# Will this change to a Trainium2 kernel pass its check?

The kernel runs 3 model parts in a row (vitl, musicgen, llama1b) on the 8 cores of one Trainium2 chip. It is written with Tile and Bass and kept as a source tree under src/, which a build step joins into one file. The check builds it, runs it in the instruction-level simulator with the race detector on, and compares the outputs with a reference. The source before the change passes.

## The change

~~~diff
--- a/src/common/arena.py
+++ b/src/common/arena.py
@@ -31,10 +31,10 @@
 _work, _top = _ends(_w, WORK)
 PLAN |= _work
 PLAN["vitl_entry"] = PLAN["llama_down"]
-PLAN["vitl_rows"] = (PLAN["llama_down"][0] + 6 * KB, PLAN["llama_down"][0] + 14 * KB)
+PLAN["vitl_y"] = PLAN["mg_ck"]
+PLAN["vitl_rows"] = (PLAN["vitl_wq"][0], PLAN["vitl_wo"][1])
 PLAN["mg_rows"] = (PLAN["mg_wq"][0], PLAN["mg_wo"][1])
 PLAN["llama_hid"] = (PLAN["vitl_up"][0], PLAN["vitl_down"][1])
-PLAN["llama_diag"] = (PLAN["vitl_wq"][0], PLAN["vitl_wk"][1])
 assert BASE + _top <= END, BASE + _top - END
 class Arena:
     def __init__(self, nc):
--- a/src/common/consts.py
+++ b/src/common/consts.py
@@ -82,8 +82,9 @@
     with k.section("table") as s:
         s.act(k.nc.scalar.activation(out=k.consts.dummy[:, 1:2], in_=k.consts.dummy[:, 0:1], func=func))
         s.rest(k.consts.dummy)
-def warm(k, rows, bank, n):
-    with k.section("warm") as s:
+def fill(k, n, bank, rows=None):
+    rows = k.filler if rows is None else rows
+    with k.section("fill") as s:
         for _ in range(n):
             ins = k.nc.tensor.matmul(k.banks[bank][:], lhsT=k.consts.ident[:], rhs=rows, start=True, stop=True)
         s.pe(ins)
--- a/src/common/stream.py
+++ b/src/common/stream.py
@@ -1,10 +1,10 @@
 RING = 24
-SMALL, LARGE = 2048, 4096
+RUN = 512
 class Stream:
     def __init__(self, core):
         self.core, self.next = core, 0
         self.ring = [core.tc.alloc_semaphore(f"load{i}") for i in range(RING)]
-    def pump(self, loads, name, piece=SMALL, behind=(), together=False):
+    def pump(self, loads, name, behind=(), together=False):
         nc, tc = self.core.nc, self.core.tc
         if behind:
             with self.core.section(f"{name}_behind") as s:
@@ -17,25 +17,18 @@
                 sem, raised = self.ring[self.next % RING], 0
                 self.next += 1
                 for tensor, source in group:
-                    for dst, src in pieces(tensor, source, piece):
+                    for dst, src in in_runs(tensor, source):
                         nc.sync.dma_start(out=dst, in_=src).then_inc(sem, 16)
                         raised += 16
                 done[(sem, raised)] = [t[:] for t in self.core.tensors_of(*(tensor for tensor, _ in group))]
 def behind_own(w):
     return w.rearrange("(q p e) c -> p q (e c)", q=4, e=2)
-def pieces(tensor, src, piece):
+def in_runs(tensor, src):
     dst = tensor[:]
     if len(dst.shape) == 3 and dst.shape[1] == 2 * src.shape[1]:
         dst = dst.rearrange("p (q e) c -> p q (e c)", e=2)
-    shape = dst.shape
-    cols = min(piece, shape[-1])
-    if len(shape) == 2:
-        for at in range(0, shape[1], cols):
-            yield dst[:, at : at + cols], src[:, at : at + cols]
-        return
-    rows = piece // cols
-    for j in range(0, shape[1], rows):
-        end = min(j + rows, shape[1])
-        for at in range(0, shape[2], cols):
-            yield dst[:, j:end, at : at + cols], src[:, j:end, at : at + cols]
+    if len(dst.shape) == 2:
+        return [(dst, src)]
+    cols = dst.shape[2]
+    return [(dst[:, :, at : at + RUN], src[:, :, at : at + RUN]) for at in range(0, cols, RUN)] if cols > RUN else [(dst, src)]
 
--- a/src/llama1b/merge.py
+++ b/src/llama1b/merge.py
@@ -1,10 +1,10 @@
-from src.common.ops import A, F, LEFT, RIGHT
+from src.common.ops import F, LEFT, RIGHT
 def diagonals(k, p):
     with k.section("llama_diag") as s:
         for a in (0, 1):
             for j in range(8):
-                s.dve(k.nc.vector.tensor_scalar(out=p.diag[:, a, j, :], in0=k.consts.ident[:], scalar1=k.gains[f"g{a}"][:, j : j + 1], scalar2=None, op0=A.mult))
-        s.until(s.dve, p.diag, k.consts.ident, k.gains.wide)
+                s.act(k.nc.scalar.activation(out=p.diag[:, a, j, :], in_=k.consts.ident[:], func=F.Copy, scale=k.first[f"g{a}"][:, j : j + 1]))
+        s.until(s.act, p.diag, k.consts.ident, k.first.wide)
 def merge(k, p, units, banks):
     nc = k.nc
     with k.section("llama_merge") as s:
--- a/src/llama1b/plan.py
+++ b/src/llama1b/plan.py
@@ -5,9 +5,9 @@
     def __init__(self, k):
         a, ins = k.arena, k.ins
         self.ins = {n.removeprefix("llama1b_"): ins[n] for n in ins if n.startswith("llama1b_")}
-        pieces = lambda n, shape, at=0: [a.place(f"llama_{n}", f"llama_{n}{i}", shape, BF16, at=8192 * ((i + at) % 4)) for i in range(4)]
+        pieces = lambda n, shape: [a.place(f"llama_{n}", f"llama_{n}{i}", shape, BF16, at=8192 * i) for i in range(4)]
         self.gate, self.up = pieces("gate", [128, 4, 1024]), pieces("up", [128, 4, 1024])
-        self.down = pieces("down", [128, 2, 2048], 2)
+        self.down = pieces("down", [128, 2, 2048])
         hid = lambda name, shape, dtype=BF16: a.place("llama_hid", f"l_{name}", shape, dtype)
         many = lambda n, name, *spec: [hid(f"{name}{i}", *spec) for i in range(n)]
         self.hidT = many(4, "hidT", [128, 2, ROWS])
@@ -16,7 +16,7 @@
         self.odd = hid("odd", [128, ROWS])
         self.square, self.root = hid("square", [128, 8, ROWS]), hid("root", [ROWS, 2], F32)
         self.parts, self.scale = hid("parts", [ROWS, 2, ROWS]), hid("scale", [128, ROWS], F32)
-        self.diag = a.place("llama_diag", "l_diag", [128, 2, 8, 128], BF16)
+        self.diag = a.place("all", "l_diag", [128, 2, 8, 128], BF16, at=0)
         self.xT = a.place("hT", "l_xT", [128, 8, 8, 12], BF16, at=0)
         w = k.half[0]
         self.send, self.recv = w.send, w.recv
--- a/src/musicgen/prepare.py
+++ b/src/musicgen/prepare.py
@@ -22,8 +22,8 @@
         s.dve(nc.vector.memset(p.zero[:], 0.0))
         s.until(s.pe, p.memT, p.ck, p.cv)
         s.until(s.dve, p.kT, p.v, p.zero, bank)
-def products(p):
-    return [([p.wq, p.wk, p.wv], "b_a", p.bias, None)], [([p.cq], "b_c", p.cbias, None), ([p.up], "b_m", p.ubias, None)]
+def products(p, name):
+    return {"attn": [([p.wq, p.wk, p.wv], "b_a", p.bias, None)], "cross": [([p.cq], "b_c", p.cbias, None)], "mlp": [([p.up], "b_m", p.ubias, None)]}[name]
 def scale(k, p, name, gain, tiles=range(8)):
     fold.scale(k, f"mg_scale_{name}", [getattr(p, name)], gain, tiles)
 
--- a/src/schedule.py
+++ b/src/schedule.py
@@ -33,18 +33,19 @@
     k.stream = Stream(k)
     k.half = [Half(k, h) for h in (0, 1)]
     v, m, l = VitlPlan(k), MgPlan(k), LlamaPlan(k)
-    k.first, k.gains = Gains(k, "first", v.first), Gains(k, "gains", [*v.gains, *m.gains, *l.gains])
+    k.first, k.gains = Gains(k, "first", [*v.first, *l.gains]), Gains(k, "gains", [*v.gains, *m.gains])
+    k.filler = m.wo[:, 0:512]
     k.x = Exchange(k, [l.xT, *l.all, *(t for w in k.half for t in (*w.recv, w.hT, w.rows, w.rows1))])
     with tc.manual_schedule(engines={E.Activation, E.DVE, E.Pool, E.SP}):
         stages(k, v, m, l, outs)
     k.x.close()
 def stages(k, v, m, l, outs):
-    loads, merging = l.loads(), llama_merge.Merging(k, l)
-    enter(k, v, m)
-    out = vitl(k, v, m, l, loads, merging)
-    musicgen(k, v, m, l, loads, merging, out)
-    llama1b(k, m, l, loads, merging, outs, v.y[1])
-def enter(k, v, m):
+    merging = llama_merge.Merging(k, l)
+    enter(k, v, m, l)
+    out = vitl(k, v, m, l, merging)
+    musicgen(k, v, m, l, merging, out)
+    llama1b(k, m, l, merging, outs)
+def enter(k, v, m, l):
     x, (first, second) = k.x, k.half
     vitl_enter.load(k, v)
     k.first.load(k.nc.scalar)
@@ -52,41 +53,43 @@
     vitl_enter.load_biases(k, v)
     consts.build(k)
     mine, (early, _, _) = v.loads(), m.loads()
-    k.stream.pump(mine[:3], "vitl_load", LARGE)
+    k.stream.pump(mine[:3], "vitl_load")
     consts.preload(k, F.Exp)
     vitl_enter.scales(k, v)
     k.first.spread(7)
     for w in k.half:
         vitl_enter.leave(k, v, w.h)
         x.normed(w)
+    llama_merge.diagonals(k, l)
     consts.rest(k)
     v.cols.spread(6)
-    consts.warm(k, v.wk[:, 0:4, :], 1, 7)
+    consts.fill(k, 9, 1, v.wk[:, 0:4, :])
     vitl_enter.heads(k, v, 0)
     k.stream.pump(k.gains.loads(), "gain_load", behind=[first.hT])
-    k.stream.pump(mine[3:], "vitl_load3", LARGE)
-    k.stream.pump(early, "mg_load", LARGE)
+    k.stream.pump(mine[3:], "vitl_load3")
+    k.stream.pump(early[:7], "mg_load")
     vitl_enter.heads(k, v, 1)
-def vitl(k, v, m, l, loads, merging):
+def vitl(k, v, m, l, merging):
     x, (first, second) = k.x, k.half
     own = [vitl_own.attention(k, v, h) for h in (0, 1)]
     out = [vitl_own.result(k, v, h) for h in (0, 1)]
-    attn_products, other_products = mg_prepare.products(m)
-    _, up, down = m.loads()
+    loads, (early, _, _) = l.loads(), m.loads()
     vitl_attn.peaks(k, v, 0)
+    consts.fill(k, 8, 4, v.wk[:, 0:4, :])
     vitl_attn.divide(k, v, 0)
     vitl_attn.turn(k, v, 0)
     k.gains.spread(4)
     vitl_attn.weigh(k, v, 0)
     vitl_attn.project(k, v, 0)
     x.scatter_half(first)
+    vitl_attn.peaks(k, v, 1)
     own[0].open()
-    vitl_attn.peaks(k, v, 1)
     fold.products(k, "vitl_fold", [vitl_mlp.products(v)], 3)
+    consts.fill(k, 4, 2)
     vitl_attn.divide(k, v, 1)
     vitl_attn.turn(k, v, 1, (0,))
     own[0].sums()
-    k.stream.pump(up, "mg_load1", behind=[first.recv[1]])
+    k.stream.pump([*early[7:], *loads[0:1]], "llama_load0", behind=[first.recv[1]])
     vitl_attn.turn(k, v, 1, (1,))
     own[0].scales()
     fold.biases(k, "vitl_fold_out", [vitl_mlp.products(v)], 3)
@@ -100,52 +103,56 @@
     own[0].low()
     vitl_mlp.scale(k, v)
     consts.preload(k, F.Sigmoid)
-    fold.products(k, "mg_fold", attn_products, 3)
-    fold.biases(k, "mg_fold_out", attn_products, 3)
+    fold.products(k, "mg_fold", mg_prepare.products(m, "attn"), 3)
+    fold.biases(k, "mg_fold_out", mg_prepare.products(m, "attn"), 3)
     own[1].open()
+    consts.fill(k, 6, 2)
     vitl_mlp.up(k, v, 0, (0, 1, 2))
-    k.stream.pump(loads[0:2], "llama_load0", behind=[first.hT])
+    k.stream.pump(loads[1:3], "llama_load1", behind=[first.hT])
     own[1].sums()
     vitl_mlp.up(k, v, 0, (3,))
     own[1].scales()
     own[1].normalize()
-    vitl_mlp.down(k, v, 0)
+    mg_prepare.scale(k, m, "wq", "g_a")
+    vitl_mlp.down(k, v, 0, (0,))
+    mg_prepare.scale(k, m, "wk", "g_a", range(4))
+    vitl_mlp.down(k, v, 0, (1,))
     x.scatter_half(first)
     own[1].leave()
     x.normed(second)
     own[1].low()
     out[0].open()
-    llama_merge.diagonals(k, l)
-    fold.products(k, "mg_fold1", other_products, 3)
-    fold.biases(k, "mg_fold1_out", other_products, 3)
+    mg_prepare.source_flip(k, m)
+    mg_prepare.scale(k, m, "wk", "g_a", range(4, 8))
+    merging.some(1, 0)
+    mg_prepare.source(k, m)
+    mg_prepare.scale(k, m, "wv", "g_a", range(4))
     out[0].sums()
+    k.stream.pump(loads[3:4], "llama_load3", behind=[first.recv[1]])
+    consts.fill(k, 3, 3)
     out[0].scales()
-    k.stream.pump(loads[2:3], "llama_load2", behind=[first.recv[1]])
     vitl_mlp.up(k, v, 1, (0,))
     out[0].normalize()
     vitl_mlp.up(k, v, 1, (1,))
     out[0].leave()
     x.normed(first)
+    mg_prepare.scale(k, m, "wv", "g_a", range(4, 8))
     vitl_mlp.up(k, v, 1, (2, 3))
-    mg_prepare.scale(k, m, "wq", "g_a")
     vitl_mlp.down(k, v, 1)
     x.scatter_half(second)
-    mg_prepare.scale(k, m, "wk", "g_a")
-    mg_prepare.scale(k, m, "wv", "g_a")
     consts.preload(k, F.Exp)
-    merging.some(2, 0)
-    out[1].open()
     return out[1]
-def musicgen(k, v, m, l, loads, merging, out):
+def musicgen(k, v, m, l, merging, out):
     x, (first, second) = k.x, k.half
     own = [mg_own.attention(k, h, v.y[h]) for h in (0, 1)]
     cross = [mg_own.cross(k, h) for h in (0, 1)]
     result = mg_own.result(k, 0)
-    _, _, down = m.loads()
+    loads, (_, up, down) = l.loads(), m.loads()
     mg_attn.heads(k, m, 0)
-    k.stream.pump(loads[3:5], "llama_load3", behind=[first.hT])
+    k.stream.pump(loads[4:6], "llama_load4", behind=[first.hT])
+    out.open()
     mg_attn.peaks(k, m, 0)
-    mg_prepare.source_flip(k, m)
+    merging.some(2, 1)
     mg_attn.divide(k, m, 0)
     out.sums()
     mg_attn.turn(k, m, 0)
@@ -153,15 +160,17 @@
     mg_attn.weigh(k, m, 0)
     mg_attn.project(k, m, 0)
     x.scatter_half(first)
+    own[0].open()
+    merging.some(3, 0)
     out.normalize()
     out.leave()
     x.normed(second)
-    own[0].open()
-    mg_prepare.source(k, m)
-    merging.some(4, 0)
+    fold.products(k, "mg_fold_c", mg_prepare.products(m, "cross"), 3)
+    fold.biases(k, "mg_fold_c_out", mg_prepare.products(m, "cross"), 3)
     mg_prepare.scale(k, m, "cq", "g_c")
     own[0].sums()
-    k.stream.pump(loads[5:6], "llama_load5", behind=[first.recv[1]])
+    k.stream.pump(loads[6:7], "llama_load6", behind=[first.recv[1]])
+    consts.fill(k, 3, 3)
     own[0].scales()
     mg_attn.heads(k, m, 1, ("qk",))
     own[0].normalize()
@@ -170,10 +179,12 @@
     mg_attn.heads(k, m, 1, ("v",))
     own[0].low()
     mg_attn.peaks(k, m, 1)
-    merging.some(2, 0)
+    merging.some(4, 0)
     mg_attn.divide(k, m, 1)
     mg_cross.query(k, m, 0)
-    k.stream.pump(loads[6:8], "llama_load6", behind=[first.hT])
+    k.stream.pump([*up, *loads[7:8]], "llama_load7", behind=[first.hT])
+    k.pool_after(first.hT)
+    seen = x.gather(6, v.y[0], first.rows, hold=True)
     mg_attn.turn(k, m, 1)
     mg_cross.peaks(k, m, 0)
     mg_attn.weigh(k, m, 1)
@@ -184,91 +195,91 @@
     mg_cross.weigh(k, m, 0)
     mg_cross.project(k, m, 0)
     x.scatter_half(first)
+    cross[0].open()
+    merging.some(3, 0)
+    fold.products(k, "mg_fold_m", mg_prepare.products(m, "mlp"), 3)
+    fold.biases(k, "mg_fold_m_out", mg_prepare.products(m, "mlp"), 3)
+    mg_prepare.scale(k, m, "up", "g_m")
     own[1].open()
+    cross[0].sums()
+    k.stream.pump(down, "mg_load2", behind=[first.recv[1]])
     own[1].sums()
-    cross[0].open()
+    cross[0].scales()
     own[1].scales()
-    merging.some(4, 0)
+    cross[0].normalize()
+    cross[0].leave()
+    x.normed(first)
     own[1].normalize()
     own[1].leave()
     x.normed(second)
+    cross[0].low()
     own[1].low()
-    cross[0].sums()
-    k.stream.pump(down, "mg_load2", behind=[first.recv[1]])
-    cross[0].scales()
-    mg_prepare.scale(k, m, "up", "g_m", range(2))
-    cross[0].normalize()
-    cross[0].leave()
-    x.normed(first)
-    cross[0].low()
+    merging.some(4, 0)
+    consts.preload(k, F.Gelu_apprx_tanh)
+    consts.fill(k, 4, 3)
+    mg_mlp.up(k, m, 0)
+    k.stream.pump(loads[8:10], "llama_load8", behind=[first.hT])
+    seen()
     mg_cross.query(k, m, 1)
-    mg_prepare.scale(k, m, "up", "g_m", range(2, 8))
+    mg_mlp.down(k, m, 0)
+    x.scatter_half(first)
+    k.pool_after(first.recv[1])
+    x.gather(7, v.y[1], second.rows)
+    result.open()
+    consts.preload(k, F.Exp)
     mg_cross.peaks(k, m, 1)
-    merging.some(2, 0)
-    mg_cross.divide(k, m, 1)
-    consts.preload(k, F.Gelu_apprx_tanh)
-    mg_mlp.up(k, m, 0, (0, 1))
-    k.stream.pump(loads[8:10], "llama_load8", behind=[first.hT])
-    mg_cross.turn(k, m, 1)
-    mg_mlp.up(k, m, 0, (2, 3))
-    mg_cross.weigh(k, m, 1)
-    k.pool_after(first.hT)
-    seen = x.gather(6, v.y[0], first.rows, hold=True)
-    mg_mlp.down(k, m, 0, (0,))
-    mg_cross.project(k, m, 1)
-    mg_mlp.down(k, m, 0, (1,))
-    seen()
-    x.scatter_half(first)
-    x.scatter_half(second)
-    result.open()
-    merging.some(6, 0)
-    cross[1].open()
+    merging.some(5, 0)
     result.sums()
     llama_rows.leave(k, l)
     x.gather(4, l.odd, l.xT)
-    cross[1].sums()
-    merging.some(4, 1)
-    cross[1].scales()
-    cross[1].normalize()
-    cross[1].leave()
-    x.normed(second)
-    cross[1].low()
-    merging.some(4, 0)
-def llama1b(k, m, l, loads, merging, outs, y):
-    x, (first, second) = k.x, k.half
-    result = mg_own.result(k, 1)
+    mg_cross.divide(k, m, 1)
+    mg_cross.turn(k, m, 1)
+    merging.some(6, 0)
+    mg_cross.weigh(k, m, 1)
+    mg_cross.project(k, m, 1)
+    x.scatter_half(second)
+    cross[1].open()
+def llama1b(k, m, l, merging, outs):
+    x, (first, second) = k.x, k.half
+    loads, cross, result = l.loads(), mg_own.cross(k, 1), mg_own.result(k, 1)
     llama_gate.gate(k, l, 0)
+    k.stream.pump(loads[10:12], "llama_load10", behind=[l.xT])
     llama_rows.scale(k, l)
     llama_gate.gate(k, l, 1)
+    cross.sums()
     merging.some(len(merging.units), 1)
     llama_gate.gate(k, l, 2)
+    cross.scales()
+    cross.normalize()
     llama_gate.gate(k, l, 3)
+    cross.leave()
+    x.normed(second)
+    consts.preload(k, F.Silu)
     for g in range(4):
         llama_gate.hidden(k, l, g)
-    k.pool_after(l.xT)
-    x.gather(7, y, second.rows)
+    cross.low()
+    consts.preload(k, F.Gelu_apprx_tanh)
     x.gather(6, first.top, first.rows1)
     for w in k.half:
         store_half(k, outs[0], w.h, w.rows)
-    store_half(k, outs[1], 0, first.rows1)
-    k.stream.pump(loads[10:12], "llama_load10")
-    mg_mlp.up(k, m, 1)
     for c in (0, 1):
         llama_down.down(k, l, c, (0, 1, 2, 3))
     x.scatter(0, l.send[0], l.recv[0])
+    mg_mlp.up(k, m, 1)
+    store_half(k, outs[1], 0, first.rows1)
+    llama_down.down(k, l, 2, (0, 1, 2, 3))
     mg_mlp.down(k, m, 1)
     x.scatter_half(second)
-    result.open()
-    llama_down.down(k, l, 2, (0, 1, 2, 3))
     llama_down.own(k, l, 0)
-    x.gather(6, l.y[0], l.all[0])
+    x.gather(4, l.y[0], l.all[0])
     llama_down.down(k, l, 3, (0, 1, 2, 3))
     x.scatter(1, l.send[1], l.recv[1])
     store(k.nc.sync, outs[2][:, 0:1024], l.all[0], 12)
+    result.open()
     result.sums()
     x.gather(5, second.top, second.rows1)
     llama_down.own(k, l, 1)
-    x.gather(7, l.y[1], l.all[1])
+    x.gather(0, l.y[1], l.all[1])
     store_half(k, outs[1], 1, second.rows1)
     store(k.nc.scalar, outs[2][:, 1024:2048], l.all[1], 12)
 
--- a/src/vitl/plan.py
+++ b/src/vitl/plan.py
@@ -11,7 +11,7 @@
         self.up = a.place("vitl_up", "vitl_up", [128, 8, 512], BF16)
         self.down = a.place("vitl_down", "vitl_down", [128, 4, 1024], BF16)
         entry = lambda name, shape, dtype=BF16: a.place("vitl_entry", name, shape, dtype)
-        self.y = [entry(f"vitl_y{h}", [128, 256]) for h in (0, 1)]
+        self.y = [a.place("vitl_y", f"vitl_y{h}", [128, 256], BF16) for h in (0, 1)]
         self.xown = [entry(f"xown{h}", [96, 256]) for h in (0, 1)]
         self.scaled = [entry(f"xscaled{h}", [128, 192], F32) for h in (0, 1)]
         self.b_o, self.b_down = (a.place("const", f"vitl_{n}", [4, 256], BF16) for n in ("b_o", "b_down"))
~~~

## Review

The change moves vitl_y onto mg_ck, moves vitl_rows, puts l_diag at the start of "all", rewrites the load pieces and reorders many stages. Which files exist in src/, so that the deciding code can be opened?

~~~text
$ wc -l src/*
    1 src/NAME
    1 src/__init__.py
  206 src/build.py
    1 src/common/__init__.py
   51 src/common/arena.py
   12 src/common/banks.py
   90 src/common/consts.py
   54 src/common/core.py
   26 src/common/exchange.py
   32 src/common/fold.py
   66 src/common/mix.py
   11 src/common/mlp.py
    7 src/common/norm.py
   22 src/common/ops.py
   82 src/common/owner.py
   32 src/common/project.py
   41 src/common/softmax.py
   40 src/common/stream.py
   58 src/common/vectors.py
   28 src/common/work.py
    1 src/llama1b/__init__.py
    3 src/llama1b/config.py
   31 src/llama1b/down.py
   21 src/llama1b/gate.py
   28 src/llama1b/merge.py
   35 src/llama1b/plan.py
   32 src/llama1b/rows.py
   16 src/main.py
    1 src/musicgen/__init__.py
   22 src/musicgen/attn.py
    1 src/musicgen/config.py
   25 src/musicgen/cross.py
   16 src/musicgen/mlp.py
    7 src/musicgen/own.py
   27 src/musicgen/plan.py
   28 src/musicgen/prepare.py
  273 src/schedule.py
    1 src/vitl/__init__.py
   16 src/vitl/attn.py
    1 src/vitl/config.py
   59 src/vitl/enter.py
   30 src/vitl/mlp.py
    7 src/vitl/own.py
   29 src/vitl/plan.py
 1571 total
~~~

How does src/common/arena.py compute the regions in PLAN, and which names share bytes?

~~~text
$ cat -n src/common/arena.py | sed -n '1,75p'
1	from src.common.ops import BF16, F32
2	SIZE = {BF16: 2, F32: 4}
3	BASE, END = 16512, 229344
4	KB = 1024
5	WEIGHTS = {
6	    "vitl_wq": 2 * KB, "vitl_wk": 2 * KB, "vitl_wv": 2 * KB, "vitl_wo": 2 * KB,
7	    "vitl_up": 8 * KB, "vitl_down": 8 * KB,
8	    "mg_wq": 2 * KB, "mg_wk": 2 * KB, "mg_wv": 2 * KB, "mg_wo": 2 * KB,
9	    "mg_cq": 2 * KB, "mg_ck": 1536, "mg_cv": 1536, "mg_co": 2 * KB,
10	    "mg_up": 8 * KB, "mg_down": 8 * KB,
11	    "llama_gate": 32 * KB, "llama_up": 32 * KB, "llama_down": 32 * KB,
12	}
13	WORK = {
14	    "all": 2 * 4 * KB,
15	    "hT": 2 * 3 * KB,
16	    "send": 4 * 2 * KB,
17	    "recv": 4 * 2 * KB,
18	    "probs": 4 * 1536,
19	    "flipT": 4 * 1536,
20	    "heads": 3840,
21	    "own": 2 * 2 * KB,
22	    "const": 7 * KB,
23	}
24	def _ends(start, sizes):
25	    out = {}
26	    for name, size in sizes.items():
27	        out[name] = (start, start + size)
28	        start += size
29	    return out, start
30	PLAN, _w = _ends(0, WEIGHTS)
31	_work, _top = _ends(_w, WORK)
32	PLAN |= _work
33	PLAN["vitl_entry"] = PLAN["llama_down"]
34	PLAN["vitl_rows"] = (PLAN["llama_down"][0] + 6 * KB, PLAN["llama_down"][0] + 14 * KB)
35	PLAN["mg_rows"] = (PLAN["mg_wq"][0], PLAN["mg_wo"][1])
36	PLAN["llama_hid"] = (PLAN["vitl_up"][0], PLAN["vitl_down"][1])
37	PLAN["llama_diag"] = (PLAN["vitl_wq"][0], PLAN["vitl_wk"][1])
38	assert BASE + _top <= END, BASE + _top - END
39	class Arena:
40	    def __init__(self, nc):
41	        self.nc, self.used = nc, {}
42	    def place(self, region, name, shape, dtype, at=None):
43	        lo, hi = PLAN[region]
44	        size = SIZE[dtype]
45	        for n in shape[1:]:
46	            size *= n
47	        if at is None:
48	            at = self.used.get(region, 0)
49	            self.used[region] = at + (size + 31) // 32 * 32
50	        assert lo + at + size <= hi, (region, name, at, size, hi - lo)
51	        return self.nc.alloc_sbuf_tensor_at(name, list(shape), dtype, offset=BASE + lo + at)
~~~

arena.py lines 30 to 51 place each region by fixed offsets, with vitl_entry over llama_down. Open hazards: vitl_y over mg_ck, vitl_rows over the vitl weights, l_diag in "all", reordered banks. Where does src/llama1b/plan.py place gate, up, down, hid, diag and xT, and in which order does loads yield the pieces?

~~~text
$ cat -n src/llama1b/plan.py | sed -n '1,35p'
1	from src.common.ops import BF16, F32
2	from src.common.stream import behind_own
3	from src.llama1b.config import ROWS
4	class Plan:
5	    def __init__(self, k):
6	        a, ins = k.arena, k.ins
7	        self.ins = {n.removeprefix("llama1b_"): ins[n] for n in ins if n.startswith("llama1b_")}
8	        pieces = lambda n, shape, at=0: [a.place(f"llama_{n}", f"llama_{n}{i}", shape, BF16, at=8192 * ((i + at) % 4)) for i in range(4)]
9	        self.gate, self.up = pieces("gate", [128, 4, 1024]), pieces("up", [128, 4, 1024])
10	        self.down = pieces("down", [128, 2, 2048], 2)
11	        hid = lambda name, shape, dtype=BF16: a.place("llama_hid", f"l_{name}", shape, dtype)
12	        many = lambda n, name, *spec: [hid(f"{name}{i}", *spec) for i in range(n)]
13	        self.hidT = many(4, "hidT", [128, 2, ROWS])
14	        self.g, self.u, self.act = (many(2, name, [128, 2, ROWS], F32) for name in ("g", "u", "act"))
15	        self.y = many(2, "y", [128, 256])
16	        self.odd = hid("odd", [128, ROWS])
17	        self.square, self.root = hid("square", [128, 8, ROWS]), hid("root", [ROWS, 2], F32)
18	        self.parts, self.scale = hid("parts", [ROWS, 2, ROWS]), hid("scale", [128, ROWS], F32)
19	        self.diag = a.place("llama_diag", "l_diag", [128, 2, 8, 128], BF16)
20	        self.xT = a.place("hT", "l_xT", [128, 8, 8, 12], BF16, at=0)
21	        w = k.half[0]
22	        self.send, self.recv = w.send, w.recv
23	        self.all = [a.place("all", f"l_all{q}", [128, 8, 256], BF16) for q in (0, 1)]
24	        g = self.ins["g_m"]
25	        self.gains = [("g0", g[0:1024]), ("g1", g[1024:2048])]
26	    def wide(self, name):
27	        w = self.ins[name]
28	        for half in (0, 1):
29	            rows = behind_own(w[1024 * half : 1024 * half + 1024, :])
30	            for q in (0, 2):
31	                yield rows[:, q : q + 2, :]
32	    def loads(self):
33	        rows = self.ins["w_down"][:, :].rearrange("(m p) e -> p m e", p=128)
34	        gate, up = (list(zip(t, self.wide(n))) for t, n in ((self.gate, "w_gate"), (self.up, "w_up")))
35	        return [w[i] for t in (0, 1) for w in (gate, up) for i in (t, t + 2)] + [(t, rows[:, 2 * i : 2 * i + 2, :]) for i, t in enumerate(self.down)]
~~~

The regions and the plan show y (1024 bytes) now over mg_ck, vitl_rows over vitl_wq to vitl_wo, l_diag (4096 bytes) over l_all0, and llama down0 now at entry offset 0. How do sections in src/common/core.py release tensors?

~~~text
$ cat -n src/common/core.py | sed -n '1,54p'
1	from concourse import mybir
2	from src.common.arena import Arena
3	from src.common.banks import Banks
4	ENGINES = ("pe", "act", "dve", "pool", "sp")
5	SETS = 8
6	class Count:
7	    def __init__(self, sem):
8	        self.sem, self.n = sem, 0
9	    def __call__(self, ins, by=1):
10	        ins.then_inc(self.sem, by)
11	        self.n += by
12	        return self.n
13	class Section:
14	    def __init__(self, core, name):
15	        self.core, self.name, self.done, self.last = core, name, {}, []
16	        turn = core.turn % SETS
17	        core.turn += 1
18	        self.counts = self.pe, self.act, self.dve, self.pool, self.sp = [Count(s) for s in core.sets[turn]]
19	    def __enter__(self):
20	        self.guard = self.core.tc.tile_critical(name=self.name, done=self.done)
21	        self.guard.__enter__()
22	        return self
23	    def ends(self, count, *tensors):
24	        self.done.setdefault((count.sem, count.n), []).extend(t[:] for t in tensors)
25	    def until(self, count, *tensors):
26	        self.last.append((count, tensors))
27	    def rest(self, *tensors):
28	        self.last += [(count, tensors) for count in self.counts]
29	    def __exit__(self, *exc):
30	        for count, tensors in [*self.last, *((count, ()) for count in self.counts)]:
31	            if count.n:
32	                self.done.setdefault((count.sem, count.n), []).extend(t[:] for t in tensors)
33	        return self.guard.__exit__(*exc)
34	class Core:
35	    def __init__(self, tc, ins, outs):
36	        self.tc, self.nc, self.ins, self.outs = tc, tc.nc, ins, outs
37	        self.arena, self.banks = Arena(tc.nc), Banks(tc.nc)
38	        self.sets = [[tc.alloc_semaphore(f"s{i}_{e}") for e in ENGINES] for i in range(SETS)]
39	        self.turn = 0
40	    def section(self, name):
41	        return Section(self, name)
42	    def half_banks(self, h):
43	        return [self.banks.of(h, 1, i) for i in (0, 1)]
44	    def pool_after(self, tensor):
45	        g = self.nc.gpsimd
46	        with self.section("pool_after") as s:
47	            g.keepalive_nop([g.lower_ap(tensor[:])])
48	            s.pool(g.nop())
49	            s.until(s.pool, tensor)
50	    def tensors_of(self, *views, but=()):
51	        found = {v.tensor.name: v.tensor for v in (x[:] for x in views)}
52	        for t in but:
53	            found.pop(t[:].tensor.name, None)
54	        return list(found.values())
~~~

core.py showed sections releasing tensors by count. Which banks, which engines and which tensors do the steps in src/common/owner.py use, and in which step is y written?

~~~text
$ cat -n src/common/owner.py | sed -n '1,80p'
1	from src.common.ops import A, F, QUAD, quarter
2	COLS = slice(0, 256)
3	def both(k, w):
4	    return [(k.consts.ident[:], w.top[:]), (k.consts.ident[:], w.low[:])]
5	class Own:
6	    def __init__(self, k, name, w, parts, out, norm=True):
7	        self.k, self.name, self.w, self.parts, self.out, self.norm = k, name, w, parts, out, norm
8	        self.bank, self.side = (k.banks.of(w.h, 0, i) for i in (0, 1))
9	    def section(self, step):
10	        return self.k.section(f"{self.name}_{step}")
11	    def open(self):
12	        k, c = self.k, self.k.consts
13	        with self.section("open") as s:
14	            for i, (lhsT, rows) in enumerate(self.parts):
15	                ins = k.nc.tensor.matmul(self.bank[:, COLS], lhsT=lhsT, rhs=rows, start=i == 0, stop=False)
16	            if self.norm:
17	                ins = k.nc.tensor.matmul(self.side[:, 0:2], lhsT=c.unit[:], rhs=c.eps[:, 0:2], start=True, stop=False)
18	            s.pe(ins)
19	            s.until(s.pe, self.bank, *k.tensors_of(*(x for pair in self.parts for x in pair)), *([self.side, c.unit, c.eps] if self.norm else []))
20	    def sums(self):
21	        k, nc, w, m, bank = self.k, self.k.nc, self.w, self.w.moments, self.bank
22	        with self.section("sums") as s:
23	            for t in (0, 1):
24	                for q in range(4):
25	                    ins = nc.tensor.matmul(bank[QUAD * q : QUAD * q + QUAD, COLS], lhsT=k.consts.sel[:, t, :], rhs=w.recv[t][:, quarter(q)],
26	                                           start=False, stop=t == 1)
27	            free = s.pe.sem, s.pe(ins)
28	            if self.norm:
29	                dve = s.dve
30	                nc.vector.wait_ge(*free)
31	                n = dve(nc.vector.bn_stats(out=m.raw[:, 0, :], in_=bank[:, COLS]))
32	                free = dve.sem, n
33	                nc.vector.wait_ge(dve.sem, n)
34	                n = dve(nc.vector.bn_aggr(out=m.mv[:], in_=m.raw[:, 0, :]))
35	                nc.vector.wait_ge(dve.sem, n)
36	                dve(nc.vector.scalar_tensor_tensor(out=m.mv[:, 1:2], in0=m.mv[:, 0:1], scalar=m.mv[:, 0:1], in1=m.mv[:, 1:2], op0=A.mult, op1=A.add))
37	                s.until(dve, m.raw, m.mv)
38	            nc.scalar.wait_ge(*free)
39	            s.act(nc.scalar.activation(out=self.out[:], in_=bank[:, COLS], func=F.Copy))
40	            s.until(s.act, self.out, bank)
41	            s.until(s.pe, *w.recv, k.consts.sel)
42	    def scales(self):
43	        k, nc, m, side = self.k, self.k.nc, self.w.moments, self.side
44	        with self.section("scales") as s:
45	            p = s.pe(nc.tensor.matmul(side[:, 0:2], lhsT=k.consts.avg[:], rhs=m.mv[:], start=False, stop=True))
46	            nc.vector.wait_ge(s.pe.sem, p)
47	            n = s.dve(nc.vector.tensor_copy(out=m.rs[:, 0:2], in_=side[:, 0:2]))
48	            nc.vector.wait_ge(s.dve.sem, n)
49	            s.dve(nc.vector.tensor_copy(out=m.mean[:], in_=m.rs[:, 0:1]))
50	            s.ends(s.dve, m.mean)
51	            n = s.dve(nc.vector.scalar_tensor_tensor(out=m.rs[:, 2:3], in0=m.rs[:, 0:1], scalar=m.rs[:, 0:1], in1=m.rs[:, 1:2],
52	                                                     op0=A.mult, op1=A.subtract, reverse1=True))
53	            nc.gpsimd.wait_ge(s.dve.sem, n)
54	            s.pool(nc.gpsimd.tensor_tensor(out=m.rs[:, 3:4], in0=m.rs[:, 2:3], in1=k.consts.power[:], op=A.pow))
55	            s.until(s.pe, m.mv, k.consts.avg)
56	            s.until(s.dve, side)
57	            s.until(s.pool, m.rs, k.consts.power)
58	    def normalize(self):
59	        nc, w, m = self.k.nc, self.w, self.w.moments
60	        with self.section("norm") as s:
61	            n = s.dve(nc.vector.tensor_scalar(out=w.centred[:], in0=self.bank[:, COLS], scalar1=m.mean[:], scalar2=None, op0=A.subtract))
62	            nc.vector.wait_ge(s.dve.sem, n)
63	            s.dve(nc.vector.tensor_scalar(out=w.yn[:], in0=w.centred[:], scalar1=m.rs[:, 3:4], scalar2=None, op0=A.mult))
64	            s.until(s.dve, w.yn, w.centred, m.mean, m.rs, self.bank)
65	    def leave(self):
66	        spread(self.k, f"{self.name}_leave", self.w, self.w.yn, self.k.consts.comp, self.w.yT)
67	    def low(self):
68	        w = self.w
69	        with self.section("low") as s:
70	            s.dve(self.k.nc.vector.tensor_tensor(out=w.low[:], in0=self.bank[:, COLS], in1=self.out[:], op=A.subtract))
71	            s.until(s.dve, w.low, self.out, self.bank)
72	def spread(k, name, w, rows, sel, out):
73	    nc, side = k.nc, k.banks.of(w.h, 0, 1)
74	    n = sel.shape[1]
75	    with k.section(name) as s:
76	        for e in (0, 1):
77	            ins = nc.tensor.matmul(side[:, 128 + n * e : 128 + n * e + n], lhsT=rows[:, e::2], rhs=sel[:], start=True, stop=True)
78	        nc.vector.wait_ge(s.pe.sem, s.pe(ins))
79	        s.dve(nc.vector.tensor_copy(out=out[:].rearrange("p (q e i) -> p e q i", q=4, e=2),
80	                                    in_=side[:, 128 : 128 + 2 * n].rearrange("p (e q i) -> p e q i", q=4, e=2)))
~~~

owner.py showed that sums writes its out by ACT. Which lines of src/ place a tensor in an arena region, and which name y?

~~~text
$ grep -rnE 'place\(|entry\(|vitl_rows|\.y\[|\.y\b|banks\[|ident' src
src/vitl/plan.py:9:        self.wq, self.wk, self.wv = (a.place(f"vitl_{n}", f"vitl_{n}", [128, 8, 128], BF16) for n in ("wq", "wk", "wv"))
src/vitl/plan.py:10:        self.wo = a.place("vitl_wo", "vitl_wo", [128, 1024], BF16)
src/vitl/plan.py:11:        self.up = a.place("vitl_up", "vitl_up", [128, 8, 512], BF16)
src/vitl/plan.py:12:        self.down = a.place("vitl_down", "vitl_down", [128, 4, 1024], BF16)
src/vitl/plan.py:13:        entry = lambda name, shape, dtype=BF16: a.place("vitl_entry", name, shape, dtype)
src/vitl/plan.py:14:        self.y = [entry(f"vitl_y{h}", [128, 256]) for h in (0, 1)]
src/vitl/plan.py:15:        self.xown = [entry(f"xown{h}", [96, 256]) for h in (0, 1)]
src/vitl/plan.py:16:        self.scaled = [entry(f"xscaled{h}", [128, 192], F32) for h in (0, 1)]
src/vitl/plan.py:17:        self.b_o, self.b_down = (a.place("const", f"vitl_{n}", [4, 256], BF16) for n in ("b_o", "b_down"))
src/vitl/plan.py:18:        self.gate = [a.place("flipT", f"vitl_gate{m}", [128, 192], F32, at=768 * m) for m in range(4)]
src/vitl/plan.py:23:        self.bup = a.place("const", "vitl_up_bias", [128, 4], F32)
src/vitl/plan.py:24:        self.bgate = a.place("const", "vitl_gate_bias", [128, 4], F32)
src/vitl/enter.py:15:    nc, m, c, bank, dve = k.nc, p.moments, k.consts, k.banks[0], k.nc.vector
src/vitl/enter.py:40:    nc, w, m, c, bank, dve = k.nc, k.half[h], p.moments, k.consts, k.banks[2 + h], k.nc.vector
src/vitl/own.py:7:    return Own(k, f"vitl_out{h}", k.half[h], [*both(k, k.half[h]), bias(k, p.b_down)], p.y[h])
src/musicgen/plan.py:7:        self.wq, self.wk, self.wv, self.cq = (a.place(f"mg_{n}", f"mg_{n}", [128, 8, 128], BF16) for n in ("wq", "wk", "wv", "cq"))
src/musicgen/plan.py:8:        self.ck, self.cv = (a.place(f"mg_{n}", f"mg_{n}", [128, 6, 128], BF16) for n in ("ck", "cv"))
src/musicgen/plan.py:9:        self.wo, self.co = (a.place(f"mg_{n}", f"mg_{n}", [128, 1024], BF16) for n in ("wo", "co"))
src/musicgen/plan.py:10:        self.up = a.place("mg_up", "mg_up", [128, 8, 512], BF16)
src/musicgen/plan.py:11:        self.down = a.place("mg_down", "mg_down", [128, 4, 1024], BF16)
src/musicgen/plan.py:12:        self.mem = a.place("vitl_entry", "mem", [128, 768], BF16)
src/musicgen/plan.py:13:        self.memT = a.place("vitl_entry", "memT", [128, 6, 128], BF16)
src/musicgen/plan.py:14:        self.kT = a.place("heads", "mem_kT", [128, 128], BF16)
src/musicgen/plan.py:15:        self.v = a.place("heads", "mem_v", [128, 128], BF16)
src/musicgen/plan.py:16:        self.bias = a.place("const", "mg_bias", [128, 3], F32)
src/musicgen/plan.py:17:        self.cbias = a.place("const", "mg_cbias", [128, 1], F32)
src/musicgen/plan.py:18:        self.ubias = a.place("const", "mg_ubias", [128, 4], F32)
src/musicgen/plan.py:19:        self.zero = a.place("const", "mg_zero", [128, 1], F32)
src/musicgen/own.py:3:    return Own(k, f"mg_own{h}", k.half[h], [(k.consts.ident[:], rows[:])], k.half[h].top)
src/musicgen/prepare.py:5:    nc, bank = k.nc, k.banks[2]
src/musicgen/prepare.py:9:            ins = nc.tensor.transpose(b[:, 128 * j : 128 * j + 128], p.mem[:, j::6], k.consts.ident[:])
src/musicgen/prepare.py:12:        s.until(s.pe, p.mem, k.consts.ident)
src/musicgen/prepare.py:15:    nc, bank = k.nc, k.banks[2]
src/schedule.py:46:    llama1b(k, m, l, loads, merging, outs, v.y[1])
src/schedule.py:141:    own = [mg_own.attention(k, h, v.y[h]) for h in (0, 1)]
src/schedule.py:216:    seen = x.gather(6, v.y[0], first.rows, hold=True)
src/schedule.py:264:    x.gather(6, l.y[0], l.all[0])
src/schedule.py:271:    x.gather(7, l.y[1], l.all[1])
src/common/mix.py:12:                    ins = nc.tensor.transpose(bank[0:n, col : col + TILE], w.probs[t][:, head, n * i : n * i + n], k.consts.ident[0:TILE, 0:TILE])
src/common/mix.py:22:        s.until(s.pe, *(w.probs[t] for t in tiles), k.consts.ident)
(131 lines in all)
~~~

So sums of the vitl result writes y by ACT. The fills, source_flip and source write banks 1, 2, 3 and 4. Which indexes does src/common/banks.py give to each half's owner and side banks?

~~~text
$ cat -n src/common/banks.py | sed -n '1,12p'
1	from src.common.ops import BF16, F32
2	class Banks:
3	    def __init__(self, nc):
4	        self.t = [nc.alloc_psum_tensor(f"bank{i}", [128, 512], F32) for i in range(8)]
5	    def of(self, half, tile, i):
6	        return self.t[4 * half + 2 * tile + i]
7	    def half(self, half):
8	        return self.t[4 * half : 4 * half + 4]
9	    def __getitem__(self, i):
10	        return self.t[i]
11	def b16(bank):
12	    return bank[:].bitcast(BF16)
~~~

Which bank does each merging unit use in src/llama1b/merge.py, and until when does it read the diagonals and hold its accumulation?

~~~text
$ cat -n src/llama1b/merge.py | sed -n '1,28p'
1	from src.common.ops import A, F, LEFT, RIGHT
2	def diagonals(k, p):
3	    with k.section("llama_diag") as s:
4	        for a in (0, 1):
5	            for j in range(8):
6	                s.dve(k.nc.vector.tensor_scalar(out=p.diag[:, a, j, :], in0=k.consts.ident[:], scalar1=k.gains[f"g{a}"][:, j : j + 1], scalar2=None, op0=A.mult))
7	        s.until(s.dve, p.diag, k.consts.ident, k.gains.wide)
8	def merge(k, p, units, banks):
9	    nc = k.nc
10	    with k.section("llama_merge") as s:
11	        for i, (w, j, side) in enumerate(units):
12	            cols, upper, lower = (LEFT, RIGHT)[side], w[j // 4], w[2 + j // 4]
13	            bank = banks[i % len(banks)]
14	            if i >= len(banks):
15	                nc.tensor.wait_ge(s.act.sem, i + 1 - len(banks))
16	            for a, rows in enumerate((upper, lower)):
17	                ins = nc.tensor.matmul(bank[:], lhsT=p.diag[:, a, j, :], rhs=rows[:, j % 4, cols], start=a == 0, stop=a == 1)
18	            nc.scalar.wait_ge(s.pe.sem, s.pe(ins))
19	            s.act(nc.scalar.activation(out=upper[:, j % 4, cols], in_=bank[:], func=F.Copy))
20	        s.until(s.pe, p.diag, *k.tensors_of(*(w[2 + j // 4] for w, j, _ in units)))
21	        s.until(s.act, *k.tensors_of(*(w[j // 4] for w, j, _ in units)), *banks[: len(units)])
22	class Merging:
23	    def __init__(self, k, p):
24	        self.k, self.p = k, p
25	        self.units = [(w, j, side) for t in (0, 4) for w in (p.gate, p.up) for side in (0, 1) for j in range(t, t + 4)]
26	    def some(self, n, half):
27	        now, self.units = self.units[:n], self.units[n:]
28	        merge(self.k, self.p, now, self.k.half_banks(half))
~~~

Half h owns banks 4h (owner), 4h+1 (side) and merges in 4h+2, 4h+3; 28 units precede the gate in both orders. cross[1] is now opened in banks 4 and 5 before the gates, and bank 4 is still read by cross.low after hidden. Which banks do the llama gate steps use?

~~~text
$ grep -rnE 'bank|def |matmul|until|wait_ge|diag|copy|activation' src/llama1b/gate.py
4:def gate(k, p, g):
5:    bank = k.banks[g]
8:            group(k, s, by_core(bank[:, ROWS * i : ROWS * i + ROWS]), [(w[j // 4][:, j % 4, 128 * m : 128 * m + 128], p.xT[:, :, j, :]) for j in range(8)])
9:        s.until(s.pe, p.xT, *p.gate[0:2], *p.up[0:2], bank)
10:def hidden(k, p, g):
11:    nc, bank, act, dve = k.nc, k.banks[g], k.nc.scalar, k.nc.vector
14:    view = lambda i: bank[:, 2 * ROWS * i : 2 * ROWS * i + 2 * ROWS].rearrange("p (m t) -> p m t", m=2)
16:        act.wait_ge(s.dve.sem, s.dve(dve.tensor_tensor(out=gate[:], in0=view(0), in1=r, op=A.mult)))
17:        n = s.act(act.activation(out=mid[:], in_=gate[:], func=F.Silu))
18:        dve.wait_ge(s.dve.sem, s.dve(dve.tensor_tensor(out=up[:], in0=view(1), in1=r, op=A.mult)))
19:        dve.wait_ge(s.act.sem, n)
21:        s.until(s.dve, p.scale, gate, up, mid, p.hidT[g], bank)
~~~

Gate and hidden use banks 0 to 3. Which banks, readers and writers does src/llama1b/rows.py use for the scale step that now runs while cross[1] is open?

~~~text
$ cat -n src/llama1b/rows.py | sed -n '1,32p'
1	from src.common.ops import A, F
2	from src.common.owner import spread
3	from src.llama1b.config import EPS, ROWS, WIDTH
4	def leave(k, p):
5	    w = k.half[0]
6	    spread(k, "llama_odd", w, w.top, k.consts.odd, p.odd)
7	def by_core(ap):
8	    return ap.rearrange("p (r u) -> p r u", r=8)
9	def scale(k, p):
10	    nc, bank, r, eye = k.nc, k.banks[7], p.root, k.consts.ident[0:ROWS, 0:ROWS]
11	    with k.section("llama_scale") as s:
12	        nc.tensor.wait_ge(s.act.sem, s.act(nc.scalar.activation(out=p.square[:].rearrange("p j (r u) -> p r j u", r=8), in_=p.xT[:], func=F.Square)))
13	        for j in range(8):
14	            ins = nc.tensor.matmul(bank[0:ROWS, 0:1], lhsT=p.square[:, j, :], rhs=k.consts.full[:, 0:1], start=j == 0, stop=j == 7)
15	        nc.vector.wait_ge(s.pe.sem, s.pe(ins))
16	        n = s.dve(nc.vector.tensor_scalar(out=r[:, 0:1], in0=bank[0:ROWS, 0:1], scalar1=1.0 / WIDTH, scalar2=EPS, op0=A.mult, op1=A.add))
17	        nc.gpsimd.wait_ge(s.dve.sem, n)
18	        s.pool(nc.gpsimd.tensor_tensor(out=r[:, 1:2], in0=r[:, 0:1], in1=k.consts.power[0:ROWS, :], op=A.pow))
19	        s.until(s.act, p.xT)
20	        s.until(s.pe, p.square, k.consts.full)
21	        s.until(s.dve, bank)
22	        s.until(s.pool, k.consts.power, r)
23	    with k.section("llama_spread") as s:
24	        nc.vector.wait_ge(s.dve.sem, s.dve(nc.vector.tensor_scalar(out=p.parts[:, 0, :], in0=eye, scalar1=r[:, 1:2], scalar2=None, op0=A.mult)))
25	        n = s.dve(nc.vector.scalar_tensor_tensor(out=p.parts[:, 1, :], in0=eye, scalar=r[:, 1:2], in1=p.parts[:, 0, :], op0=A.mult, op1=A.subtract))
26	        nc.tensor.wait_ge(s.dve.sem, n)
27	        for i in (0, 1):
28	            ins = nc.tensor.matmul(bank[:, 0:ROWS], lhsT=k.consts.full[0:ROWS, :], rhs=p.parts[:, i, :], start=i == 0, stop=i == 1)
29	        nc.vector.wait_ge(s.pe.sem, s.pe(ins))
30	        s.dve(nc.vector.tensor_copy(out=p.scale[:], in_=bank[:, 0:ROWS]))
31	        s.until(s.pe, p.parts, k.consts.full)
32	        s.until(s.dve, r, k.consts.ident, p.scale, bank)
~~~

The scale uses bank 7. Which banks does src/llama1b/down.py use in down and own, since musicgen's up, down and result for half 1 are now placed among them?

~~~text
$ cat -n src/llama1b/down.py | sed -n '1,31p'
1	from src.common.ops import F, LEFT, QUAD, RIGHT, quarter
2	from src.common.owner import COLS
3	from src.llama1b.config import ROWS
4	def down(k, p, c, groups):
5	    nc, bank = k.nc, k.banks[c]
6	    with k.section(f"llama_down{c}{groups[0]}") as s:
7	        for m in (m for g in groups for m in (2 * g, 2 * g + 1)):
8	            ins = nc.tensor.matmul(bank[0:ROWS, :], lhsT=p.hidT[m // 2][:, m % 2, :], rhs=p.down[m // 2][:, m % 2, 512 * c : 512 * c + 512], start=m == 0, stop=m == 7)
9	        n = s.pe(ins)
10	        s.until(s.pe, *(t[g] for g in groups for t in (p.hidT, p.down)))
11	        if groups[-1] < 3:
12	            s.until(s.pe, bank)
13	            return
14	        out, cols = p.send[c // 2], (LEFT, RIGHT)[c % 2]
15	        if c % 2 == 0:
16	            nc.scalar.wait_ge(s.pe.sem, n)
17	            s.act(nc.scalar.activation(out=out[:, cols], in_=bank[0:ROWS, :], func=F.Copy))
18	        else:
19	            nc.vector.wait_ge(s.pe.sem, n)
20	            s.dve(nc.vector.tensor_copy(out=out[:, cols], in_=bank[0:ROWS, :]))
21	        s.until(s.act if c % 2 == 0 else s.dve, out, bank)
22	def own(k, p, q):
23	    nc, bank, top = k.nc, k.banks[2 * q], k.half[0].top
24	    with k.section(f"llama_own{q}") as s:
25	        nc.tensor.matmul(bank[:, COLS], lhsT=k.consts.pick[:], rhs=top[:], start=True, stop=False)
26	        for i in range(4):
27	            ins = nc.tensor.matmul(bank[QUAD * i : QUAD * i + QUAD, COLS], lhsT=k.consts.sel12[:], rhs=p.recv[q][:, quarter(i)], start=False, stop=True)
28	        nc.scalar.wait_ge(s.pe.sem, s.pe(ins))
29	        s.act(nc.scalar.activation(out=p.y[q][:], in_=bank[:, COLS], func=F.Copy))
30	        s.until(s.pe, p.recv[q], k.consts.sel12, k.consts.pick, top)
31	        s.until(s.act, p.y[q], bank)
~~~

Gate and hidden use banks 0 to 3, the scale bank 7, down banks 0 to 3, so banks 4 and 5 stay free for cross[1]. The diagonals now use an ACT Copy with an AP scale. Does any src line already run an ACT Copy with an AP as scale?

~~~text
$ grep -rnE 'scale=[a-zA-Z_.]+(\[|\.)|func=F\.Copy' src
src/musicgen/prepare.py:11:        s.act(nc.scalar.activation(out=p.memT[:].rearrange("p j t -> p (j t)"), in_=b[:, 0:768], func=F.Copy))
src/common/mix.py:17:                s.act(nc.scalar.activation(out=dst, in_=src, func=F.Copy))
src/common/mix.py:62:    s.act(nc.scalar.activation(out=w.send[t][:, LEFT], in_=left[0:TILE, :], func=F.Copy))
src/common/owner.py:39:            s.act(nc.scalar.activation(out=self.out[:], in_=bank[:, COLS], func=F.Copy))
src/common/project.py:32:    s.act(nc.scalar.activation(out=w.v[:].rearrange("p t e -> p (t e)"), in_=bank[0:TILE, 0:256], func=F.Copy))
src/llama1b/down.py:17:            s.act(nc.scalar.activation(out=out[:, cols], in_=bank[0:ROWS, :], func=F.Copy))
src/llama1b/down.py:29:        s.act(nc.scalar.activation(out=p.y[q][:], in_=bank[:, COLS], func=F.Copy))
src/llama1b/merge.py:19:            s.act(nc.scalar.activation(out=upper[:, j % 4, cols], in_=bank[:], func=F.Copy))
~~~

That grep showed eight ACT Copy lines and none with an AP scale, so whether such a scale is accepted stays open. The banks, bytes and loads that were opened show no conflict. Does the changed kernel pass the check?

## Verdict

1. The change moves y over mg_ck, vitl_rows over vitl_wq to vitl_wo, l_diag over l_all0 and down0 to entry offset 0, reuses slots 4 and 0, and adds fills.
2. y: formerly in entry. ck is last read by PE in source, which releases it in prepare.py, and source now stands before out[0].sums, where owner.py line 39 writes y.
3. l_diag: formerly on vitl_wq and vitl_wk. The last merge precedes gates 2 and 3, down 0 to 2, scatter 0 and own 0, which precede the gather into l_all0.
4. Banks: fills use 1, 2, 3 and 4, owners 0, 1, 4 and 5. The bank 1 and 4 fills precede the opens there. cross[1] keeps to 4 and 5, while gate and hidden use 0 to 3, scale 7, merge 6 and 7. mix.py and softmax.py were not read.
5. Slots: xT is consumed before scatter 0, hence before slot 4 is reused; recv[0] is consumed by own 0 before slot 0 is reused.
6. Loads: gate and up pieces are pumped before their 32 units.
7. The heaviest open risk is Copy with an AP scale in diagonals; it is likely accepted.

Forecast: passes.

## The check

~~~text
tile_stack_vitl_musicgen_llama1b.py: 37 modules, 1403 lines
Relative error of output 0 in the simulator: 3.860e-03
Relative error of output 1 in the simulator: 5.912e-03
Relative error of output 2 in the simulator: 6.879e-03
1 passed
~~~

## What the pass rests on

The check printed 1 passed with output errors of 3.860e-03, 5.912e-03 and 6.879e-03, which answers the question with a pass. The placement of y over mg_ck rests on source coming before out[0].sums. Does the kernel fail when only that order is turned round?

vitl_y0 takes 512 bytes per partition at the start of mg_ck, while mg_ck holds 1536. The changed schedule therefore calls mg_prepare.source, whose section releases ck at src/musicgen/prepare.py line 23, before out[0].sums, where ACT writes y[0] (src/common/owner.py line 39). With source after sums, the first 512 bytes of ck have been overwritten by y[0] when PE reads them for the keys, so the check of reads should report bytes last written through another tensor.

~~~diff
--- a/src/schedule.py
+++ b/src/schedule.py
@@ -125,9 +125,9 @@
     mg_prepare.source_flip(k, m)
     mg_prepare.scale(k, m, "wk", "g_a", range(4, 8))
     merging.some(1, 0)
-    mg_prepare.source(k, m)
     mg_prepare.scale(k, m, "wv", "g_a", range(4))
     out[0].sums()
+    mg_prepare.source(k, m)
     k.stream.pump(loads[3:4], "llama_load3", behind=[first.recv[1]])
     consts.fill(k, 3, 3)
     out[0].scales()
~~~

Likely a bad read: the build should pass, and the simulator should stop at a PE read of mg_ck in the source section, because those bytes were last written through vitl_y0; the message should say potentially conflicting.

~~~text
tile_stack_vitl_musicgen_llama1b.py: 37 modules, 1403 lines
E   concourse.bass_interp.WorkerFailure: Worker process crashed during simulation: 1 (exit code 1), 2 (exit code 1), 3 (exit code 1), 4 (exit code 1), 5 (exit code 1), 6 (exit code 1), 8 (exit code 1)
E   Worker 1 raised RuntimeError: Attempt to read data for sbuf tensor timed_kernel/mg_ck_188 (id: 100) accessed memory that's potentially conflicting with
E     - timed_kernel/vitl_y0_164 (debug: Some(OpDebugInfo(OpDebugInfoData { op_name: None, tensorizer_id: None, filename: Some("tile_stack_vitl_musicgen_llama1b.py"), lineno: Some(77), bass_funcname: Some("common_arena__Arena.place"), kernel_name: Some("test_tile_stack_vitl_musicgen_llama1b:timed_kernel"), 
E    [len(self.mem_ids) = 170]
E   caused by RuntimeError: in instruction I-1267: OpDebugInfo(OpDebugInfoData { op_name: None, tensorizer_id: None, filename: Some("tile_stack_vitl_musicgen_llama1b.py"), lineno: Some(24), bass_funcname: Some("common_ops__group"), kernel_name: Some("test_tile_stack_vitl_musicgen_llama1b:timed_kernel"), 
E   (The other workers' errors are in this exception's `raised`, and on stderr.)
1 failed
~~~

## Why

In the changed src/common/arena.py, vitl_y starts on the bytes of mg_ck, and src/schedule.py calls mg_prepare.source before out[0].sums. The source section releases ck at src/musicgen/prepare.py line 23, and ACT writes y[0] at src/common/owner.py line 39. That version passed. With source moved after out[0].sums, worker 1 stopped at a read of mg_ck potentially conflicting with vitl_y0, which bears out this one order. The runs do not isolate vitl_rows, l_diag over l_all0, the reused slots 4 and 0, the fills, or the ACT Copy with an AP scale; the pass covers them only together. With y[0] on mg_ck, source before out[0].sums held and source after it failed, while with y in vitl_entry, as before the change, source after out[0].sums held.

Read before the verdict: src/common/arena.py:1-75, src/llama1b/plan.py:1-35, src/common/core.py:1-54, src/common/owner.py:1-80, src/common/banks.py:1-12, src/llama1b/merge.py:1-28, src/llama1b/rows.py:1-32, src/llama1b/down.py:1-31.
